# Will this change to a Trainium2 kernel pass its check?

The kernel runs 3 model parts in a row (pythia1b, helium, granmoe) on the 8 cores of one Trainium2 chip. It is written with Tile and Bass and kept as a source tree under src/, which a build step joins into one file. The check builds it, runs it in the instruction-level simulator with the race detector on, and compares the outputs with a reference. The source before the change passes.

## The change

~~~diff
--- a/src/common/exchange.py
+++ b/src/common/exchange.py
@@ -2,11 +2,11 @@
 from concourse.replica_groups import get_dma_mask_from_physical, logical_to_physical_core_id
 from src.common.order import Mark
 from src.common.shapes import CORES, OWN
-NODE_CORES = 128
+NODE_CORES, ALL_ENGINES = 128, 16
 class Port:
     def __init__(self, k, name):
         self.arrived, self.sent = (k.tc.alloc_semaphore(f"{kind}_{name}") for kind in ("arrived", "sent"))
-        self.total, self.to_root = 0, False
+        self.total, self.own = 0, k.pool.remote_dma_broadcast_local_sem_inc
 def _open(k, name, after):
     port = k.ports[name] = Port(k, name)
     k.hold(k.pool, *after)
@@ -28,23 +28,21 @@
                 k.pool.remote_dma(to(rank), source, port.arrived, port.sent, root.pnc, root.rid, mask)
             if rank:
                 k.pool.sem_inc(port.arrived, sum(_engines(r) for r in range(CORES)) * len(transfers))
-        for port, (_, transfers, _) in zip(ports, jobs):
-            k.pool.wait_ge(port.sent, _engines(rank) * len(transfers))
+            if _engines(rank) < ALL_ENGINES:
+                k.pool.sem_inc(port.sent, (ALL_ENGINES - _engines(rank)) * len(transfers))
         assert mask.bit_count() == _engines(rank)
     for port, (name, transfers, _) in zip(ports, jobs):
-        port.total = sum(_engines(r) for r in range(CORES)) * len(transfers)
-        port.to_root = True
+        port.total, port.own = sum(_engines(r) for r in range(CORES)) * len(transfers), ALL_ENGINES * len(transfers)
         k.ports[name] = port
 def all_sent(k):
-    for name, port in k.ports.items():
-        if not port.to_root:
-            k.hold(k.pool, sent(k, name))
+    for name in k.ports:
+        k.hold(k.pool, sent(k, name))
 def _engines(rank):
-    return 16 if rank < CORES // 2 else 8
+    return ALL_ENGINES if rank < CORES // 2 else 8
 def arrival(k, name):
     return Mark(k.ports[name].arrived, k.ports[name].total, None)
 def sent(k, name):
-    return Mark(k.ports[name].sent, k.pool.remote_dma_broadcast_local_sem_inc, None)
+    return Mark(k.ports[name].sent, k.ports[name].own, None)
 def signal(k, name, *after):
     port = _open(k, name, after)
     inst = k.pool.remote_sem_update_broadcast(port.arrived, port.sent)
--- a/src/granmoe/plan.py
+++ b/src/granmoe/plan.py
@@ -6,10 +6,10 @@
     ("k_past", "act", 36864, (ROWS, SEQS, LANES * HEAD), BF16, "front", "up"),
     ("v_stage", "w3", 28672, (ROWS, SEQS, LANES * HEAD), BF16, "gate_up", "gate_up"),
     ("v_past", "w3", 16384, (NEW + 1, LANES, SEQS * HEAD), BF16, "gate_up", "decode"),
-    ("g_wq", "act", 27648, (P, TILES, 2 * HEAD), BF16, "front", "up"),
-    ("g_wk", "act", 29696, (P, TILES, HEAD), BF16, "front", "up"),
-    ("g_wv", "act", 30720, (P, TILES, HEAD), BF16, "front", "up"),
-    ("f_tmp", "act", 31744, (P, 2, TILES * HEAD), F32, "front", "up"),
+    ("g_wq", "act", 49152, (P, TILES, 2 * HEAD), BF16, "front", "attend"),
+    ("g_wk", "act", 51200, (P, TILES, HEAD), BF16, "front", "attend"),
+    ("g_wv", "act", 52224, (P, TILES, HEAD), BF16, "front", "attend"),
+    ("f_tmp", "act", 53248, (P, 2, TILES * HEAD), F32, "front", "attend"),
     ("g_wo", "w2", 28672, (P, 2, 1024), BF16, "gate_up", "final"),
     ("keys_t", "act", 49152, (P, PAIRS, COLUMNS), BF16, "up", "decode"),
     ("f_q", "act", 57984, (P, TILES, 2, 2 * HEAD), BF16, "front", "decode"),
--- a/src/granmoe/prepare.py
+++ b/src/granmoe/prepare.py
@@ -33,8 +33,7 @@
     k.hold(k.pool, k.keys_made)
     k.keys_repeated = k.done("pool", k.pool.tensor_copy(k.a["keys_t"][:, :, PAST:], k.a["keys_t"][:, :, : COLUMNS - PAST]))
 def clear_parts(k):
-    k.hold(k.pool, k.gate_up_done, k.joined[-1], k.now("pool"))
-    k.parts_cleared = k.done("pool", k.pool.memset(k.a["recv_z"], 0.0))
+    k.parts_cleared = k.done("dve", k.dve.memset(k.a["recv_z"], 0.0))
 def sort_values(k, lanes):
     k.hold(k.dve, k.loaded["v_stage"])
     if LANES - 1 in lanes:
@@ -44,23 +43,24 @@
         k.values_made = k.done("dve", k.dve.tensor_copy(k.a["v_past"][:ROWS, lane].rearrange("p (b e) -> p b e", b=SEQS), source))
 def _turned(k, w, out):
     by_cos, by_sin = (k.a["f_tmp"][:, n, :].rearrange("p (d h e) -> p d h e", d=TILES, h=2) for n in range(2))
+    k.hold(k.dve, k.now("dve"))
     for n, product in enumerate((by_cos, by_sin)):
         trig = k.a["g_trig"][:, n, :].unsqueeze(1).unsqueeze(1).broadcast_to([P, TILES, 2, 32])
-        last = k.pool.tensor_tensor(product, w.rearrange("p d (h e) -> p d h e", h=2), trig, ALU.mult)
-    k.settle("pool", last)
+        yield k.done("dve", k.dve.tensor_tensor(product, w.rearrange("p d (h e) -> p d h e", h=2), trig, ALU.mult))
     c, s = by_cos, by_sin
-    k.pool.tensor_tensor(c[:, :, 0, :], c[:, :, 0, :], s[:, :, 1, :], ALU.subtract)
-    k.settle("pool", k.pool.tensor_tensor(c[:, :, 1, :], c[:, :, 1, :], s[:, :, 0, :], ALU.add))
-    k.hold(k.pool, _gained(k, k.a["f_tmp"][:, 0, :].rearrange("p (d m) -> p d m", d=TILES), out))
+    k.hold(k.dve, k.now("dve"))
+    yield k.done("dve", k.dve.tensor_tensor(c[:, :, 0, :], c[:, :, 0, :], s[:, :, 1, :], ALU.subtract))
+    yield k.done("dve", k.dve.tensor_tensor(c[:, :, 1, :], c[:, :, 1, :], s[:, :, 0, :], ALU.add))
+    k.hold(k.dve, k.now("dve"))
+    yield from _gained(k, k.a["f_tmp"][:, 0, :].rearrange("p (d m) -> p d m", d=TILES), out)
 def _gained(k, w, out):
     gain = k.a["gains"][:, GAIN_G : GAIN_G + TILES].unsqueeze(2).broadcast_to([P, TILES, HEAD])
     for copy in range(2):
-        last = k.pool.tensor_tensor(out[:, :, copy * HEAD : (copy + 1) * HEAD], w, gain, ALU.mult)
-    return k.done("pool", last)
+        yield k.done("dve", k.dve.tensor_tensor(out[:, :, copy * HEAD : (copy + 1) * HEAD], w, gain, ALU.mult))
 def fold_weights(k):
-    k.hold(k.pool, k.gains_made, k.loaded["g_wq"], k.loaded["g_wk"], k.loaded["g_wv"])
+    k.hold(k.dve, k.gains_made, k.small["rest"].now(), k.loaded["g_wq"], k.loaded["g_wk"], k.loaded["g_wv"])
     for g in range(2):
-        _turned(k, k.a["g_wq"][:, :, g * HEAD : (g + 1) * HEAD], k.a["f_q"][:, :, g, :])
-    _turned(k, k.a["g_wk"], k.a["f_k"])
-    _gained(k, k.a["g_wv"], k.a["f_v"])
+        yield from _turned(k, k.a["g_wq"][:, :, g * HEAD : (g + 1) * HEAD], k.a["f_q"][:, :, g, :])
+    yield from _turned(k, k.a["g_wk"], k.a["f_k"])
+    yield from _gained(k, k.a["g_wv"], k.a["f_v"])
 
--- a/src/helium/body.py
+++ b/src/helium/body.py
@@ -1,8 +1,9 @@
 from src.common.exchange import arrival, sent
 from src.common.fold import rows_from_tiles
+from src.granmoe import prepare
 from src.helium import down, gate_up, norm
 from src.pythia1b import finish
-FOLD_AT = (4, 5)
+FOLD_AT = (3, 4)
 def gate_and_up(k):
     k.act.preload_act_table_set("natural_log_exp_and_others")
     k.joined, k.squared = [None] * 7, [None, None]
@@ -31,6 +32,7 @@
         k.hold(engine, sent(k, "part_b"))
     banks = {d: 4 + n % 4 for n, d in enumerate(tiles)}
     if 0 in banks:
+        prepare.clear_parts(k)
         for d in (0, 1):
             down.product(k, d, banks[d], range(6))
     for d in tiles:
--- a/src/pythia1b/prompt.py
+++ b/src/pythia1b/prompt.py
@@ -1,5 +1,6 @@
 from src.common import vectors
 from src.common.shapes import P
+from src.granmoe import prepare
 from src.pythia1b import attend, mlp, norm, project, rope, spread
 UP_BANKS = (6, 1, 0, 2, 3, 4, 1, 0)
 def warm(k, count, bank=0):
@@ -64,8 +65,12 @@
     for f in (6, 7):
         mlp.gelu(k, f, 1, UP_BANKS[f], filled[f])
 def down_second_half(k):
+    steps = prepare.fold_weights(k)
     for d in range(16):
         bank = 4 + d % 4
         mlp.keep_part(k, d, "send_b", bank, mlp.down(k, d, 1, bank))
+        if d > 1:
+            for _ in range(1 + d % 2):
+                next(steps, None)
     k.parts_b = (k.now("act"), k.now("dve"))
 
--- a/src/schedule.py
+++ b/src/schedule.py
@@ -18,7 +18,7 @@
         section.finish("w_o w_down", k.down_a_done)
         section.finish("x w_v w_q w_k h_a h_m", k.up_done)
         section.finish("w_gate", k.gate_up_done)
-        section.finish("g_wq g_wk g_wv f_tmp bias_raw", k.now("pool"))
+        section.finish("bias_raw", k.now("pool"))
         k.hold(k.sp, arrival(k, "part_h1"))
         store.rows_landed(k, section, "rows_b", "rows_b")
         store.rows_landed(k, section, "rows_a", "rows_a")
@@ -45,10 +45,8 @@
     prompt.attention_and_up(k)
     k.hold(k.pool, k.softmax_done)
     project.clear(k)
-    prepare.fold_weights(k)
-    exchange.signal(k, "folded", k.now("pool"))
     prompt.down_second_half(k)
-    exchange.scatter_parts(k, "part_b", "send_b", "recv_b", *k.parts_b, arrival(k, "folded"))
+    exchange.scatter_parts(k, "part_b", "send_b", "recv_b", *k.parts_b)
     second.turn_keys(k)
     exchange.signal(k, "turned", k.keys_read)
     prepare.repeat_keys(k)
@@ -66,7 +64,6 @@
     rows_b = exchange.rows_job(k, "rows_b", "piece_b", "rows_b", k.piece_b, arrival(k, "part_a"))
     rows_a = exchange.rows_job(k, "rows_a", "piece_a", "rows_a", k.piece_a)
     exchange.to_root(k, [rows_b, rows_a])
-    prepare.clear_parts(k)
     k.shared = {}
     h_body.down_tiles(k, range(8))
     exchange.gather(k, "x", k.a["send_x"], k.a["recv_x"], *k.shared.values(), arrival(k, "gated"), k.parts_cleared)
~~~

## Review

The diff moves the g_wq, g_wk, g_wv and f_tmp tiles in src/granmoe/plan.py to offsets 49152 to 53248, where keys_t is also declared at 49152. Which tiles share those bytes of "act", and over which phases does the plan declare each of them live?

~~~text
$ cat -n src/granmoe/plan.py | sed -n '1,60p'
1	from src.common.arena import BF16, F32
2	from src.common.shapes import P
3	from src.granmoe.config import COLUMNS, HEAD, LANES, NEW, PADDED, PAIRS, ROWS, SEQS, TILES
4	SMALL = 8192
5	BUFFERS = [
6	    ("k_past", "act", 36864, (ROWS, SEQS, LANES * HEAD), BF16, "front", "up"),
7	    ("v_stage", "w3", 28672, (ROWS, SEQS, LANES * HEAD), BF16, "gate_up", "gate_up"),
8	    ("v_past", "w3", 16384, (NEW + 1, LANES, SEQS * HEAD), BF16, "gate_up", "decode"),
9	    ("g_wq", "act", 27648, (P, TILES, 2 * HEAD), BF16, "front", "up"),
10	    ("g_wk", "act", 29696, (P, TILES, HEAD), BF16, "front", "up"),
11	    ("g_wv", "act", 30720, (P, TILES, HEAD), BF16, "front", "up"),
12	    ("f_tmp", "act", 31744, (P, 2, TILES * HEAD), F32, "front", "up"),
13	    ("g_wo", "w2", 28672, (P, 2, 1024), BF16, "gate_up", "final"),
14	    ("keys_t", "act", 49152, (P, PAIRS, COLUMNS), BF16, "up", "decode"),
15	    ("f_q", "act", 57984, (P, TILES, 2, 2 * HEAD), BF16, "front", "decode"),
16	    ("f_k", "act", 62080, (P, TILES, 2 * HEAD), BF16, "front", "decode"),
17	    ("f_v", "act", 64128, (P, TILES, 2 * HEAD), BF16, "front", "decode"),
18	    ("recv_z", "w1", 45056, (P, 8, 256), BF16, "hdown", "final"),
19	    ("g_trig", "const", 3264, (P, 2, 32), BF16, "front", "final"),
20	    ("parity", "const", 2816, (P, PAIRS, 2, 2), F32, "front", "final"),
21	    ("pick_new", "const", 3008, (NEW + 1, P), BF16, "front", "final"),
22	    ("g_x", "const", 3392, (P, TILES, PADDED), BF16, "up", "decode"),
23	    ("g_sq", "w1", SMALL + 512, (P, TILES, SEQS), BF16, "hdown", "decode"),
24	    ("g_root", "w1", SMALL + 896, (P, SEQS), F32, "hdown", "decode"),
25	    ("g_mask", "w1", SMALL + 992, (P, PAIRS, 2, 2), F32, "hdown", "decode"),
26	    ("g_q", "w1", SMALL + 1184, (P, PAIRS, 2, 2), BF16, "hdown", "decode"),
27	    ("g_ktmp", "w1", SMALL + 1280, (P, PAIRS, 2), F32, "hdown", "decode"),
28	    ("g_v", "w1", SMALL + 1376, (P, SEQS), F32, "hdown", "decode"),
29	    ("g_top", "w1", SMALL + 1472, (P, 2, 48), F32, "hdown", "decode"),
30	    ("g_diff", "w1", SMALL + 1856, (P, LANES, 48), F32, "hdown", "decode"),
31	    ("g_p", "w1", SMALL + 2624, (P, LANES, 48), BF16, "hdown", "decode"),
32	    ("g_tmp", "w1", SMALL + 3008, (P, 3, 48), F32, "hdown", "decode"),
33	    ("g_mix", "const", 3904, (P, 16, 2, 2), BF16, "up", "decode"),
34	    ("g_part", "w1", SMALL + 3584, (P, 256), BF16, "hdown", "decode"),
35	    ("g_rows", "w1", SMALL + 4096, (P, 256), F32, "hdown", "final"),
36	    ("g_out", "w1", SMALL + 5120, (P, 256), BF16, "hdown", "final"),
37	]
~~~

Lines 9 to 12 of src/granmoe/plan.py show the old offsets of the four tiles, 27648 to 31744; the diff moves them to 49152 and up, where keys_t starts (line 14, declared from "up"); sizes and phase order are still to be read. Which other tiles lie in "act", what order have the phases, and where are keys_t, f_tmp, recv_z and the g_w tiles used?

~~~text
$ grep -rnE '"act", [0-9A-Z]|PHASES|"front", *"|keys_t|f_tmp|recv_z|g_w[qkv]\b|^(TILES|HEAD|PAIRS|COLUMNS|LANES|SEQS)' src
src/main.py:9:COLUMNS, ROWS, VECTOR, HEADS = (None, ALL), (ALL, None), (ALL,), (None, ALL, None, None)
src/schedule.py:21:        section.finish("g_wq g_wk g_wv f_tmp bias_raw", k.now("pool"))
src/schedule.py:81:    z = ("z", [(lambda rank: k.a["recv_z"][:, rank, :], k.a["g_part"])], (k.part_z,))
src/common/arena.py:6:PHASES = ("front", "qk", "attend", "up", "down_b", "down_a", "fold", "gate_up", "hdown", "decode", "final")
src/common/arena.py:15:        self.span = range(PHASES.index(first), PHASES.index(last) + 1)
src/common/consts.py:9:    ("ident", "const", 1856, (P, P), BF16, "front", "final"),
src/common/consts.py:10:    ("ones", "const", 2112, (P, P), BF16, "front", "final"),
src/common/consts.py:11:    ("causal", "const", 2368, (P, P), BF16, "front", "final"),
src/common/consts.py:12:    ("turn", "const", 2624, (64, 64), BF16, "front", "final"),
src/common/consts.py:13:    ("eps", "const", 2752, (P, 1), F32, "front", "final"),
src/common/consts.py:14:    ("eps_ln", "const", 2784, (P, 1), F32, "front", "final"),
src/common/shapes.py:7:TILES = 16
src/pythia1b/norm.py:3:COLUMNS = 2048
src/pythia1b/config.py:1:HEADS = 8
src/pythia1b/config.py:2:HEAD = 256
src/pythia1b/config.py:8:LANES = 8
src/pythia1b/plan.py:4:    ("x", "w1", 0, (P, 3, 2048), BF16, "front", "front"),
src/pythia1b/plan.py:5:    ("w_v", "w1", 12288, (P, 2, 2048), BF16, "front", "qk"),
src/pythia1b/plan.py:6:    ("w_q", "w1", 20480, (P, 2, 2048), BF16, "front", "qk"),
src/pythia1b/plan.py:7:    ("w_k", "w1", 28672, (P, 2, 2048), BF16, "front", "qk"),
src/pythia1b/plan.py:8:    ("h_a", "w1", 36864, (P, TILES, T), BF16, "front", "qk"),
src/pythia1b/plan.py:9:    ("h_m", "w1", 49152, (P, TILES, T), BF16, "front", "up"),
src/pythia1b/plan.py:10:    ("w_up", "w2", 0, (P, 2, 8192), BF16, "front", "up"),
src/pythia1b/plan.py:11:    ("w_o", "w3", 0, (P, 2, 2048), BF16, "front", "down_a"),
src/pythia1b/plan.py:12:    ("w_down", "w3", 8192, (P, 8, 2048), BF16, "front", "down_a"),
src/pythia1b/plan.py:13:    ("hid", "act", 0, (P, 8, T), BF16, "attend", "down_a"),
src/pythia1b/plan.py:14:    ("q_t", "act", 6144, (P, 2, T), BF16, "qk", "attend"),
src/pythia1b/plan.py:15:    ("k_t", "act", 7680, (P, 2, T), BF16, "qk", "attend"),
src/pythia1b/plan.py:16:    ("junk", "act", 12288, (P, 2048), BF16, "front", "front"),
src/pythia1b/plan.py:17:    ("v_r", "act", 13824, (P, 3, OWN), BF16, "qk", "attend"),
src/pythia1b/plan.py:18:    ("probs", "act", 11520, (P, 3, T), BF16, "attend", "attend"),
src/pythia1b/plan.py:19:    ("probs_t", "act", 9216, (P, 3, T), BF16, "attend", "attend"),
src/pythia1b/plan.py:20:    ("mix_t", "act", 15360, (P, 2, T), BF16, "attend", "down_a"),
src/pythia1b/plan.py:21:    ("rope_tab", "act", 16896, (64, 2, T), BF16, "front", "attend"),
src/pythia1b/plan.py:22:    ("rope_tmp", "act", 18432, (64, 2, T), F32, "qk", "attend"),
src/pythia1b/plan.py:23:    ("send_b", "act", 21504, (P, TILES, HALF), BF16, "down_b", "fold"),
src/pythia1b/plan.py:24:    ("recv_b", "act", 27648, (P, 8, 2 * HALF), BF16, "down_b", "fold"),
src/pythia1b/plan.py:25:    ("send_a", "act", 6144, (P, TILES, HALF), BF16, "down_a", "gate_up"),
src/pythia1b/plan.py:26:    ("recv_a", "act", 33792, (P, 8, 2 * HALF), BF16, "down_b", "gate_up"),
src/pythia1b/plan.py:27:    ("own_b", "act", 12288, (P, 2, HALF), BF16, "fold", "hdown"),
(103 lines in all)
~~~

The list stopped at 40 of 103 lines, so not all uses were shown; it gave the phase order in src/common/arena.py and recv_b in "act" at 27648, where g_wq lay. The src/schedule.py hunk drops a signal and four names from a finish. Where do fold, keys_t, section loads and the peer collectives stand in the schedule?

~~~text
$ cat -n src/schedule.py | sed -n '1,80p'
1	from src.common import consts, exchange, store, vectors
2	from src.common.exchange import arrival
3	from src.granmoe import body as g_body
4	from src.granmoe import finish as g_finish
5	from src.granmoe import load as g_load
6	from src.granmoe import prepare, project
7	from src.helium import body as h_body
8	from src.helium import load as h_load
9	from src.pythia1b import finish, load, prompt, second
10	def run(k):
11	    with k.open("constants", ends=("pool",)):
12	        consts.emit(k)
13	        prepare.constants(k)
14	    with k.open("stack") as section:
15	        layer_one(k)
16	        layer_two(k)
17	        layer_three(k)
18	        section.finish("w_o w_down", k.down_a_done)
19	        section.finish("x w_v w_q w_k h_a h_m", k.up_done)
20	        section.finish("w_gate", k.gate_up_done)
21	        section.finish("g_wq g_wk g_wv f_tmp bias_raw", k.now("pool"))
22	        k.hold(k.sp, arrival(k, "part_h1"))
23	        store.rows_landed(k, section, "rows_b", "rows_b")
24	        store.rows_landed(k, section, "rows_a", "rows_a")
25	    store.prompt_rows(k, 1, "rows_b")
26	    store.prompt_rows(k, 0, "rows_a")
27	    with k.open("final") as section:
28	        store.rows_landed(k, section, "rows_h", "rows_h")
29	        g_finish.fold(k, 1)
30	        exchange.all_sent(k)
31	    store.helium_rows(k)
32	    store.decoded(k)
33	def layer_one(k):
34	    vectors.load_gains(k)
35	    k.stream.feed(load.prompt(k))
36	    projections = load.projections(k)
37	    k.stream.feed(projections[:1], k.loaded["x0"])
38	    k.stream.feed(projections[1:2], k.loaded["x1"])
39	    k.stream.feed(projections[2:] + load.up(k))
40	    vectors.load_rest(k)
41	    k.stream.feed(load.out(k) + g_load.projections(k) + g_load.past(k, "k_past", "k_past"))
42	    prompt.front(k)
43	    prompt.projections(k)
44	    k.stream.feed(h_load.gate(k) + h_load.up_low(k), k.k_filled)
45	    prompt.attention_and_up(k)
46	    k.hold(k.pool, k.softmax_done)
47	    project.clear(k)
48	    prepare.fold_weights(k)
49	    exchange.signal(k, "folded", k.now("pool"))
50	    prompt.down_second_half(k)
51	    exchange.scatter_parts(k, "part_b", "send_b", "recv_b", *k.parts_b, arrival(k, "folded"))
52	    second.turn_keys(k)
53	    exchange.signal(k, "turned", k.keys_read)
54	    prepare.repeat_keys(k)
55	    second.up_first_half(k, range(second.BEFORE))
56	    k.folded_b = finish.fold_on_pe(k, 1, "recv_b", "own_b", 4, arrival(k, "part_b"))
57	    exchange.gather(k, "y", exchange.flat(k.a["own_b"]), k.a["recv_y"], *k.folded_b, arrival(k, "turned"))
58	    second.up_first_half(k, range(second.BEFORE, 8))
59	    k.stream.feed(h_load.up_high(k) + h_load.down(k), arrival(k, "y"), exchange.sent(k, "y"), k.up_done)
60	    second.down_first_half(k)
61	    k.stream.feed(g_load.past(k, "v_past", "v_stage") + g_load.output(k), k.down_a_done)
62	    exchange.scatter_parts(k, "part_a", "send_a", "recv_a", *k.parts_a)
63	def layer_two(k):
64	    h_body.gate_and_up(k)
65	    exchange.signal(k, "gated", k.gate_up_done, k.piece_a)
66	    rows_b = exchange.rows_job(k, "rows_b", "piece_b", "rows_b", k.piece_b, arrival(k, "part_a"))
67	    rows_a = exchange.rows_job(k, "rows_a", "piece_a", "rows_a", k.piece_a)
68	    exchange.to_root(k, [rows_b, rows_a])
69	    prepare.clear_parts(k)
70	    k.shared = {}
71	    h_body.down_tiles(k, range(8))
72	    exchange.gather(k, "x", k.a["send_x"], k.a["recv_x"], *k.shared.values(), arrival(k, "gated"), k.parts_cleared)
73	    h_body.down_tiles(k, range(8, 16, 2))
74	    prepare.sort_values(k, (0, 1))
75	    exchange.scatter_lane(k, "part_h0", "send_h", 0, "recv_h0", *k.parts_h)
76	    h_body.down_tiles(k, range(9, 16, 2))
77	    prepare.sort_values(k, (2, 3))
78	    exchange.scatter_lane(k, "part_h1", "send_h", 1, "recv_h1", *k.parts_h)
79	def layer_three(k):
80	    g_body.decode(k)
~~~

The hunk of src/granmoe/prepare.py moves the fold to the vector engine as a generator and drops holds from clear_parts. What do the functions before it do with keys_t, and which holds do they carry?

~~~text
$ cat -n src/granmoe/prepare.py | sed -n '1,68p'
1	from src.common.consts import diagonal
2	from src.common.kit import ALU
3	from src.common.shapes import P
4	from src.granmoe.config import COLUMNS, HEAD, LANES, NEW, PAST, ROWS, SEQS, TILES
5	from src.pythia1b.plan import GAIN_G
6	GROUP = 3
7	def constants(k):
8	    parity, pick = k.a["parity"], k.a["pick_new"]
9	    k.settle("pool", k.pool.memset(parity, 0.0))
10	    k.settle("pool", k.pool.memset(parity[0:64, :, 0, :], 1.0))
11	    k.settle("pool", k.pool.memset(parity[64:128, :, 1, :], 1.0))
12	    k.settle("pool", k.pool.memset(pick, 0.0))
13	    k.settle("pool", diagonal(k, pick, NEW, 1.0, step=0))
14	def transpose_keys(k, group, bank):
15	    k.bank(bank)
16	    k.hold(k.pe, k.loaded["k_past"])
17	    out = k.a.bf16(bank, P, GROUP, LANES, ROWS)
18	    for g in range(GROUP):
19	        for lane in range(LANES):
20	            for parity in range(2):
21	                b = 2 * (group * GROUP + g) + parity
22	                keys = k.a["k_past"][:, b, HEAD * lane : HEAD * (lane + 1)]
23	                half = out[HEAD * parity : HEAD * (parity + 1), g, lane, :]
24	                last = k.pe.transpose(half, keys, k.a["ident"][:ROWS, :ROWS])
25	    k.keys_read = k.done("pe", last)
26	    return k.keys_read
27	def keep_keys(k, group, bank, transposed):
28	    k.hold(k.dve, transposed)
29	    pairs = k.a["keys_t"][:, group * GROUP : (group + 1) * GROUP, :PAST]
30	    k.keys_made = k.done("dve", k.dve.tensor_copy(pairs, k.a.bf16(bank, P, GROUP, PAST)))
31	    k.release(bank, k.keys_made)
32	def repeat_keys(k):
33	    k.hold(k.pool, k.keys_made)
34	    k.keys_repeated = k.done("pool", k.pool.tensor_copy(k.a["keys_t"][:, :, PAST:], k.a["keys_t"][:, :, : COLUMNS - PAST]))
35	def clear_parts(k):
36	    k.hold(k.pool, k.gate_up_done, k.joined[-1], k.now("pool"))
37	    k.parts_cleared = k.done("pool", k.pool.memset(k.a["recv_z"], 0.0))
38	def sort_values(k, lanes):
39	    k.hold(k.dve, k.loaded["v_stage"])
40	    if LANES - 1 in lanes:
41	        k.settle("dve", k.dve.memset(k.a["v_past"][64 : NEW + 1, LANES - 1, :], 0.0))
42	    for lane in lanes:
43	        source = k.a["v_stage"].rearrange("p b (l e) -> p l b e", l=LANES)[:, lane]
44	        k.values_made = k.done("dve", k.dve.tensor_copy(k.a["v_past"][:ROWS, lane].rearrange("p (b e) -> p b e", b=SEQS), source))
45	def _turned(k, w, out):
46	    by_cos, by_sin = (k.a["f_tmp"][:, n, :].rearrange("p (d h e) -> p d h e", d=TILES, h=2) for n in range(2))
47	    for n, product in enumerate((by_cos, by_sin)):
48	        trig = k.a["g_trig"][:, n, :].unsqueeze(1).unsqueeze(1).broadcast_to([P, TILES, 2, 32])
49	        last = k.pool.tensor_tensor(product, w.rearrange("p d (h e) -> p d h e", h=2), trig, ALU.mult)
50	    k.settle("pool", last)
51	    c, s = by_cos, by_sin
52	    k.pool.tensor_tensor(c[:, :, 0, :], c[:, :, 0, :], s[:, :, 1, :], ALU.subtract)
53	    k.settle("pool", k.pool.tensor_tensor(c[:, :, 1, :], c[:, :, 1, :], s[:, :, 0, :], ALU.add))
54	    k.hold(k.pool, _gained(k, k.a["f_tmp"][:, 0, :].rearrange("p (d m) -> p d m", d=TILES), out))
55	def _gained(k, w, out):
56	    gain = k.a["gains"][:, GAIN_G : GAIN_G + TILES].unsqueeze(2).broadcast_to([P, TILES, HEAD])
57	    for copy in range(2):
58	        last = k.pool.tensor_tensor(out[:, :, copy * HEAD : (copy + 1) * HEAD], w, gain, ALU.mult)
59	    return k.done("pool", last)
60	def fold_weights(k):
61	    k.hold(k.pool, k.gains_made, k.loaded["g_wq"], k.loaded["g_wk"], k.loaded["g_wv"])
62	    for g in range(2):
63	        _turned(k, k.a["g_wq"][:, :, g * HEAD : (g + 1) * HEAD], k.a["f_q"][:, :, g, :])
64	    _turned(k, k.a["g_wk"], k.a["f_k"])
65	    _gained(k, k.a["g_wv"], k.a["f_v"])
~~~

src/schedule.py lines 48 to 56 place the fold ahead of the part_b scatter and of turn_keys; the old "folded" signal gated that scatter. src/granmoe/prepare.py line 30 copies into keys_t on the vector engine. Which other "act" and "w1" tiles share the changed bytes, and where are turn_keys, keep_keys, f_q, f_k, f_v and gains_made?

~~~text
$ grep -rnE '^    \("(recv_y|own_a|piece_|rows_|w_gate|w_up_|w_lo|w_hi|wide|bias|gains|sum|send_x|recv_x|send_h|recv_h|h_|gate|up_|joined|hid_|g_b|y_|part|raw|scale|tmp|mid|prod|norm)[a-z_0-9]*", "(act|w1)"|transpose_keys|keep_keys|turn_keys|a\["(f_q|f_k|f_v|recv_z|keys_t)"\]|gains_made =|small\[' src
src/schedule.py:52:    second.turn_keys(k)
src/schedule.py:81:    z = ("z", [(lambda rank: k.a["recv_z"][:, rank, :], k.a["g_part"])], (k.part_z,))
src/common/vectors.py:6:    count = k.small["gains"]
src/common/vectors.py:14:    count, raw = k.small["rest"], k.a["bias_raw"]
src/common/vectors.py:28:    k.hold(k.pe, k.small["gains"].now())
src/common/vectors.py:40:    k.gains_made = k.done("act", last)
src/common/vectors.py:44:    k.hold(k.pool, k.small["rest"].now())
src/pythia1b/rope.py:6:    k.hold(k.pe, k.small["rest"].now())
src/pythia1b/plan.py:8:    ("h_a", "w1", 36864, (P, TILES, T), BF16, "front", "qk"),
src/pythia1b/plan.py:9:    ("h_m", "w1", 49152, (P, TILES, T), BF16, "front", "up"),
src/pythia1b/plan.py:28:    ("own_a", "act", 13440, (P, 2, HALF), BF16, "fold", "gate_up"),
src/pythia1b/plan.py:30:    ("recv_y", "act", 39936, (P, 8, 2 * HALF), BF16, "down_b", "decode"),
src/pythia1b/plan.py:31:    ("piece_b", "act", 16896, (96, 2, OWN), BF16, "fold", "gate_up"),
src/pythia1b/plan.py:32:    ("piece_a", "act", 17920, (96, 2, OWN), BF16, "fold", "gate_up"),
src/pythia1b/finish.py:8:    k.hold(k.pe, k.small["rest"].now())
src/pythia1b/second.py:7:def turn_keys(k):
src/pythia1b/second.py:8:    transposed = [prepare.transpose_keys(k, group, bank) for group, bank in enumerate(KEY_BANKS)]
src/pythia1b/second.py:10:        prepare.keep_keys(k, group, bank, transposed[group])
src/granmoe/project.py:41:    for slot, w in enumerate((k.a["f_q"][:, :, 0, :], k.a["f_q"][:, :, 1, :], k.a["f_k"], k.a["f_v"])):
src/granmoe/project.py:52:    k.key_ready = k.done("dve", k.dve.tensor_tensor(k.a["keys_t"][:, :, PAST], k.a["g_ktmp"][:, :, 0], k.a["g_ktmp"][:, :, 1], ALU.add))
src/granmoe/finish.py:20:        last = k.pe.matmul(out, k.a["ident"], k.a["recv_z"][:, r, :], start=r == 0, stop=r == CORES - 1)
src/granmoe/prepare.py:14:def transpose_keys(k, group, bank):
src/granmoe/prepare.py:27:def keep_keys(k, group, bank, transposed):
src/granmoe/prepare.py:29:    pairs = k.a["keys_t"][:, group * GROUP : (group + 1) * GROUP, :PAST]
src/granmoe/prepare.py:34:    k.keys_repeated = k.done("pool", k.pool.tensor_copy(k.a["keys_t"][:, :, PAST:], k.a["keys_t"][:, :, : COLUMNS - PAST]))
src/granmoe/prepare.py:37:    k.parts_cleared = k.done("pool", k.pool.memset(k.a["recv_z"], 0.0))
src/granmoe/prepare.py:63:        _turned(k, k.a["g_wq"][:, :, g * HEAD : (g + 1) * HEAD], k.a["f_q"][:, :, g, :])
src/granmoe/prepare.py:64:    _turned(k, k.a["g_wk"], k.a["f_k"])
src/granmoe/prepare.py:65:    _gained(k, k.a["g_wv"], k.a["f_v"])
src/granmoe/attend.py:16:            keys = k.a["keys_t"][:, pair, ROWS * lane : ROWS * lane + P]
src/helium/plan.py:5:    ("w_gate", "w1", 0, (P, 8, 2 * HIDDEN), BF16, "attend", "gate_up"),
src/helium/plan.py:6:    ("h_up_lo", "w1", 28160, (P, 5, 2 * HIDDEN), BF16, "attend", "gate_up"),
src/helium/plan.py:7:    ("h_up_hi", "w1", 49152, (P, 3, 2 * HIDDEN), BF16, "down_a", "gate_up"),
src/helium/plan.py:9:    ("h_sq", "act", 21504, (P, 8, 2, HALF), BF16, "gate_up", "gate_up"),
src/helium/plan.py:10:    ("h_in", "act", 27648, (P, TILES, HALF), BF16, "gate_up", "gate_up"),
src/helium/plan.py:11:    ("h_hid", "act", 0, (P, 7, HALF), BF16, "gate_up", "hdown"),
src/helium/plan.py:12:    ("h_root", "act", 2688, (P, HALF), F32, "gate_up", "gate_up"),
src/helium/plan.py:13:    ("h_tmp0", "act", 3456, (P, 2, HALF), F32, "gate_up", "gate_up"),
src/helium/plan.py:14:    ("h_tmp1", "act", 68224, (P, 2, HALF), F32, "gate_up", "gate_up"),
src/helium/plan.py:15:    ("send_h", "act", 21504, (P, TILES, HALF), BF16, "hdown", "decode"),
(46 lines in all)
~~~

The schedule calls second.turn_keys directly after part_b, and keep_keys overwrites from 49152, where the moved fold tiles end up. In what order do turn_keys and the following up projection issue their copies?

~~~text
$ cat -n src/pythia1b/second.py | sed -n '1,50p'
1	from src.common.exchange import arrival
2	from src.granmoe import prepare
3	from src.helium import norm
4	from src.pythia1b import mlp
5	BEFORE = 5
6	KEY_BANKS = (4, 5, 6, 7)
7	def turn_keys(k):
8	    transposed = [prepare.transpose_keys(k, group, bank) for group, bank in enumerate(KEY_BANKS)]
9	    for group, bank in enumerate(KEY_BANKS):
10	        prepare.keep_keys(k, group, bank, transposed[group])
11	def up_first_half(k, tiles):
12	    for f in tiles:
13	        mlp.gelu(k, f, 0, f % 4, mlp.up(k, f, 0, f % 4))
14	    k.up_done = k.now("pe")
15	def down_first_half(k):
16	    for d in range(16):
17	        bank = d % 4
18	        if d == 13:
19	            k.hold(k.dve, arrival(k, "y"))
20	            k.h_in_ready = [norm.scale_input(k, n) for n in range(4)]
21	        mlp.keep_part(k, d, "send_a", bank, mlp.down(k, d, 0, bank))
22	    k.parts_a = (k.now("act"), k.now("dve"))
23	    k.down_a_done = k.now("pe")
~~~

The src/helium/body.py hunk puts clear_parts, now without a hold, into down_tiles ahead of the first products. Which waits and vector-engine work stand before it, who reads the bytes of recv_z at w1 45056 during gate_up, and what does FOLD_AT steer?

~~~text
$ cat -n src/helium/body.py | sed -n '1,60p'
1	from src.common.exchange import arrival, sent
2	from src.common.fold import rows_from_tiles
3	from src.helium import down, gate_up, norm
4	from src.pythia1b import finish
5	FOLD_AT = (4, 5)
6	def gate_and_up(k):
7	    k.act.preload_act_table_set("natural_log_exp_and_others")
8	    k.joined, k.squared = [None] * 7, [None, None]
9	    k.hold(k.act, arrival(k, "y"), sent(k, "part_b"))
10	    k.h_in_ready += [norm.scale_input(k, d) for d in range(4, 16)]
11	    for half in range(2):
12	        norm.squares(k, half)
13	    for f in range(7):
14	        banks = (2 * (f % 2), 2 * (f % 2) + 1)
15	        gated, upped = gate_up.product(k, "w_gate", f, banks[0]), gate_up.product(k, "h_up", f, banks[1])
16	        if f == 0:
17	            norm.root(k, 3)
18	            k.act.preload_act_table_set("silu_and_others")
19	        gate_up.join(k, f, banks, gated, upped)
20	        if f == 1:
21	            k.piece_b = rows_from_tiles(k, "own_b", "piece_b", 6, *k.folded_b)
22	        if f == FOLD_AT[0]:
23	            opened = finish.residual(k, 0, 4)
24	            k.hold(k.dve, arrival(k, "part_a"))
25	        if f in FOLD_AT:
26	            folded = finish.fold_lane(k, FOLD_AT.index(f), "recv_a", "own_a", 4, opened)
27	    k.piece_a = rows_from_tiles(k, "own_a", "piece_a", 4, folded)
28	    k.gate_up_done = k.now("pe")
29	def down_tiles(k, tiles):
30	    for engine in (k.act, k.dve):
31	        k.hold(engine, sent(k, "part_b"))
32	    banks = {d: 4 + n % 4 for n, d in enumerate(tiles)}
33	    if 0 in banks:
34	        for d in (0, 1):
35	            down.product(k, d, banks[d], range(6))
36	    for d in tiles:
37	        down.keep_part(k, d, banks[d], down.product(k, d, banks[d], range(6, 7) if d < 2 else range(7)))
38	    k.parts_h = (k.now("act"), k.now("dve"))
~~~

The src/common/exchange.py hunk drops the wait on port.sent, tops it up with sem_inc and lets all_sent wait for the to_root ports too. How do _open, scatter_parts, gather and to_root count, and who else increments or waits on sent?

~~~text
$ cat -n src/common/exchange.py | sed -n '1,80p'
1	from concourse.libnrt import PhysicalAddress
2	from concourse.replica_groups import get_dma_mask_from_physical, logical_to_physical_core_id
3	from src.common.order import Mark
4	from src.common.shapes import CORES, OWN
5	NODE_CORES = 128
6	class Port:
7	    def __init__(self, k, name):
8	        self.arrived, self.sent = (k.tc.alloc_semaphore(f"{kind}_{name}") for kind in ("arrived", "sent"))
9	        self.total, self.to_root = 0, False
10	def _open(k, name, after):
11	    port = k.ports[name] = Port(k, name)
12	    k.hold(k.pool, *after)
13	    return port
14	def _send(k, name, out, in_, after, **pattern):
15	    port = _open(k, name, after)
16	    inst = k.pool.remote_dma_broadcast_einops(out, in_, port.arrived, port.sent, **pattern)
17	    port.total = inst.ins.remote_sem_inc()
18	def to_root(k, jobs):
19	    ports = [Port(k, name) for name, _, _ in jobs]
20	    for arm in k.pool.switch_core_id(n=NODE_CORES):
21	        rank = arm.logical % CORES
22	        root = PhysicalAddress.from_phys(logical_to_physical_core_id(arm.logical - rank))
23	        mask = get_dma_mask_from_physical(arm.pa.phys, root.phys)
24	        for port, (_, transfers, after) in zip(ports, jobs):
25	            for mark in after:
26	                k.pool.wait_ge(mark.sem, mark.value)
27	            for to, source in transfers:
28	                k.pool.remote_dma(to(rank), source, port.arrived, port.sent, root.pnc, root.rid, mask)
29	            if rank:
30	                k.pool.sem_inc(port.arrived, sum(_engines(r) for r in range(CORES)) * len(transfers))
31	        for port, (_, transfers, _) in zip(ports, jobs):
32	            k.pool.wait_ge(port.sent, _engines(rank) * len(transfers))
33	        assert mask.bit_count() == _engines(rank)
34	    for port, (name, transfers, _) in zip(ports, jobs):
35	        port.total = sum(_engines(r) for r in range(CORES)) * len(transfers)
36	        port.to_root = True
37	        k.ports[name] = port
38	def all_sent(k):
39	    for name, port in k.ports.items():
40	        if not port.to_root:
41	            k.hold(k.pool, sent(k, name))
42	def _engines(rank):
43	    return 16 if rank < CORES // 2 else 8
44	def arrival(k, name):
45	    return Mark(k.ports[name].arrived, k.ports[name].total, None)
46	def sent(k, name):
47	    return Mark(k.ports[name].sent, k.pool.remote_dma_broadcast_local_sem_inc, None)
48	def signal(k, name, *after):
49	    port = _open(k, name, after)
50	    inst = k.pool.remote_sem_update_broadcast(port.arrived, port.sent)
51	    port.total = inst.ins.remote_sem_inc()
52	def flat(ap):
53	    return ap.rearrange("p a b -> p (a b)")
54	def scatter_parts(k, name, send, recv, *after):
55	    _send(k, name, k.a[recv], flat(k.a[send]), after, rearrange="R p (S f) -> S p R f")
56	def scatter_lane(k, name, send, lane, recv, *after):
57	    tiles = k.a[send].rearrange("p (i j) t -> p j i t", j=2)[:, lane]
58	    _send(k, name, k.a[recv], tiles, after, rearrange="R p S t -> S p R t")
59	def gather(k, name, mine, every, *after):
60	    _send(k, name, every, mine, after, repeat="R p f -> S p R f")
61	def rows_job(k, name, piece, rows, *after):
62	    def half(n):
63	        return lambda rank: k.a[rows][:, n, rank * OWN : (rank + 1) * OWN]
64	    return name, [(half(n), k.a[piece][:, n, :]) for n in range(2)], after
~~~

Lines read so far show recv_z at w1 45056 meeting h_up_lo, cleared in down_tiles behind a sent("part_b") hold; part_b losing "folded"; fold steps preceding keep_keys on the vector engine; piece_a and piece_b sends losing their wait. Which other "act" tiles share the changed bytes, and where are join and keep_part?

~~~text
$ grep -rnE '"act", (1[6-9]|2[0-9]|3[0-3]|4[0-9]|5[0-9])[0-9]{3},|def (finish|hold|done|now|settle|bank|release|join|keep_part)\(' src
src/common/kit.py:21:    def hold(self, engine, *marks):
src/common/kit.py:23:    def done(self, engine, inst):
src/common/kit.py:25:    def settle(self, engine, inst):
src/common/kit.py:29:    def now(self, engine):
src/common/kit.py:31:    def bank(self, number):
src/common/kit.py:34:    def release(self, number, *marks):
src/common/order.py:14:    def now(self):
src/common/order.py:22:    def finish(self, names, *marks):
src/common/order.py:63:def hold(k, engine, marks):
src/pythia1b/mlp.py:34:def keep_part(k, d, send, bank, filled):
src/pythia1b/plan.py:21:    ("rope_tab", "act", 16896, (64, 2, T), BF16, "front", "attend"),
src/pythia1b/plan.py:22:    ("rope_tmp", "act", 18432, (64, 2, T), F32, "qk", "attend"),
src/pythia1b/plan.py:23:    ("send_b", "act", 21504, (P, TILES, HALF), BF16, "down_b", "fold"),
src/pythia1b/plan.py:24:    ("recv_b", "act", 27648, (P, 8, 2 * HALF), BF16, "down_b", "fold"),
src/pythia1b/plan.py:26:    ("recv_a", "act", 33792, (P, 8, 2 * HALF), BF16, "down_b", "gate_up"),
src/pythia1b/plan.py:29:    ("fold_tmp", "act", 20480, (P, HALF), F32, "fold", "gate_up"),
src/pythia1b/plan.py:31:    ("piece_b", "act", 16896, (96, 2, OWN), BF16, "fold", "gate_up"),
src/pythia1b/plan.py:32:    ("piece_a", "act", 17920, (96, 2, OWN), BF16, "fold", "gate_up"),
src/granmoe/plan.py:9:    ("g_wq", "act", 27648, (P, TILES, 2 * HEAD), BF16, "front", "up"),
src/granmoe/plan.py:10:    ("g_wk", "act", 29696, (P, TILES, HEAD), BF16, "front", "up"),
src/granmoe/plan.py:11:    ("g_wv", "act", 30720, (P, TILES, HEAD), BF16, "front", "up"),
src/granmoe/plan.py:12:    ("f_tmp", "act", 31744, (P, 2, TILES * HEAD), F32, "front", "up"),
src/granmoe/plan.py:14:    ("keys_t", "act", 49152, (P, PAIRS, COLUMNS), BF16, "up", "decode"),
src/granmoe/plan.py:15:    ("f_q", "act", 57984, (P, TILES, 2, 2 * HEAD), BF16, "front", "decode"),
src/helium/down.py:15:def keep_part(k, d, bank, filled):
src/helium/plan.py:9:    ("h_sq", "act", 21504, (P, 8, 2, HALF), BF16, "gate_up", "gate_up"),
src/helium/plan.py:10:    ("h_in", "act", 27648, (P, TILES, HALF), BF16, "gate_up", "gate_up"),
src/helium/plan.py:15:    ("send_h", "act", 21504, (P, TILES, HALF), BF16, "hdown", "decode"),
src/helium/plan.py:17:    ("recv_h0", "act", 27648, (P, 8, HALF), BF16, "hdown", "decode"),
src/helium/plan.py:18:    ("recv_h1", "act", 30720, (P, 8, HALF), BF16, "hdown", "decode"),
src/helium/plan.py:19:    ("recv_x", "act", 33792, (P, 8, 192), BF16, "hdown", "decode"),
src/helium/gate_up.py:20:def join(k, f, banks, gated, upped):
~~~

The listing showed recv_b spanning 27648 to 33792 against the old g_w tiles and f_tmp, and src/common/order.py defining hold and finish. The schedule hunk drops four names from section.finish. What does finish demand of a tile, and does hold bind the next instruction or the engine?

~~~text
$ cat -n src/common/order.py | sed -n '1,80p'
1	from typing import NamedTuple
2	ENGINES = ("pe", "act", "dve", "pool", "sp")
3	class Mark(NamedTuple):
4	    sem: object
5	    value: int
6	    section: str | None
7	class Count:
8	    def __init__(self, k, name, step=1):
9	        self.k, self.sem, self.step, self.value = k, k.tc.alloc_semaphore(name), step, 0
10	    def mark(self, inst):
11	        inst.then_inc(self.sem, self.step)
12	        self.value += self.step
13	        return self.now()
14	    def now(self):
15	        return Mark(self.sem, self.value, self.k.section.name)
16	class Bank:
17	    def __init__(self, number):
18	        self.number, self.free = number, ()
19	class Section:
20	    def __init__(self, k, name, ends):
21	        self.k, self.name, self.ends, self.finished = k, name, ends, {}
22	    def finish(self, names, *marks):
23	        for name in names.split():
24	            self.finished[name] = marks
25	    def __enter__(self):
26	        k = self.k
27	        assert k.section is None
28	        k.section, k.seen = self, {}
29	        for count in k.all_counts():
30	            count.value = 0
31	        for bank in k.banks:
32	            bank.free = ()
33	        k.a.touched.clear()
34	        k.loaded.clear()
35	        self.done = {}
36	        k.tc.no_sync_barrier()
37	        self.critical = k.tc.tile_critical(name=self.name, done=self.done)
38	        self.critical.__enter__()
39	        return self
40	    def __exit__(self, kind, value, trace):
41	        k = self.k
42	        if kind is None:
43	            self.list_done()
44	        k.section = None
45	        stop = self.critical.__exit__(kind, value, trace)
46	        if kind is None:
47	            k.tc.no_sync_barrier()
48	        return stop
49	    def list_done(self):
50	        k = self.k
51	        ends = [k.counts[name].now() for name in self.ends if k.counts[name].value]
52	        lists = {(m.sem, m.value): [] for marks in self.finished.values() for m in marks}
53	        free = {f"bank{b.number}": b.free for b in k.banks}
54	        for name in sorted(k.a.touched):
55	            marks = self.finished.get(name) or free.get(name) or ends
56	            for mark in marks:
57	                assert mark.section == self.name, f"{name}: finished at a mark of section {mark.section}"
58	                lists.setdefault((mark.sem, mark.value), []).append(k.a.whole(name))
59	        for c in k.all_counts():
60	            if c.value:
61	                lists.setdefault((c.sem, c.value), [])
62	        self.done.update(lists)
63	def hold(k, engine, marks):
64	    for mark in marks:
65	        if mark is None:
66	            continue
67	        assert mark.section in (None, k.section.name), f"a mark of section {mark.section} is waited for in {k.section.name}"
68	        key = (id(engine), id(mark.sem))
69	        if k.seen.get(key, 0) < mark.value:
70	            engine.wait_ge(mark.sem, mark.value)
71	            k.seen[key] = mark.value
~~~

The body.py hunk clears recv_z at w1 45056 before 45760, the end of h_up_lo if HIDDEN is 880, while the old hold on gate_up_done is dropped. On which engine does join run, and does it wait for the last h_up product?

~~~text
$ cat -n src/helium/gate_up.py | sed -n '1,45p'
1	from src.common.kit import ACT, ALU
2	from src.common.shapes import HALF, TILES, by_tile
3	from src.helium.config import tile_rows
4	def tile_of(k, name, d):
5	    block = d // 2
6	    if name == "w_gate":
7	        return by_tile(k.a[name])[:, d, :], k.loaded[f"w_gate{block // 2}"]
8	    if block < 5:
9	        return by_tile(k.a["h_up_lo"])[:, d, :], k.loaded[f"h_up_lo{int(block > 1)}"]
10	    return by_tile(k.a["h_up_hi"])[:, d - 10, :], k.loaded["h_up_hi0"]
11	def product(k, name, f, bank):
12	    rows = tile_rows(f)
13	    k.bank(bank)
14	    out = k.a.f32(bank, rows, HALF)
15	    for d in range(TILES):
16	        w, loaded = tile_of(k, name, d)
17	        k.hold(k.pe, k.h_in_ready[d], loaded)
18	        last = k.pe.matmul(out, w[:, 128 * f : 128 * f + rows], k.a["h_in"][:, d, :], start=d == 0, stop=d == TILES - 1)
19	    return k.done("pe", last)
20	def join(k, f, banks, gated, upped):
21	    rows, slot = tile_rows(f), f % 2
22	    tmp, root = k.a[f"h_tmp{slot}"][:rows], k.a["h_root"][:rows]
23	    k.hold(k.dve, gated, k.root_ready, k.joined[f - 2] if f > 1 else None)
24	    scaled = k.done("dve", k.dve.tensor_tensor(tmp[:, 0, :], k.a.f32(banks[0], rows, HALF), root, ALU.mult))
25	    k.release(banks[0], scaled)
26	    k.hold(k.act, scaled)
27	    silu = k.done("act", k.act.activation(tmp[:, 0, :], tmp[:, 0, :], ACT.Silu))
28	    k.hold(k.dve, upped)
29	    scaled = k.done("dve", k.dve.tensor_tensor(tmp[:, 1, :], k.a.f32(banks[1], rows, HALF), root, ALU.mult))
30	    k.release(banks[1], scaled)
31	    k.hold(k.dve, silu, scaled)
32	    k.joined[f] = k.done("dve", k.dve.tensor_tensor(k.a["h_hid"][:rows, f, :], tmp[:, 0, :], tmp[:, 1, :], ALU.mult))
~~~

join at lines 28 to 32 of src/helium/gate_up.py shows the vector engine waiting for the last h_up product; order.py shows hold emitting wait_ge. That closes recv_z's bytes against h_up_lo. keep_keys waits for transposed, not for the last fold steps on its own engine: do the docs treat same-engine overwrites as ordered, and mixed increments as races?

~~~text
$ grep -rnE '[Ss]ame[ -]engine|[Rr]ace detect|[Ss]emaphore race|[Dd]ata race|write[- ]after[- ]read|WAR\b|program order|in[- ]order|own engine|drain|pipelin' docs
(library or docs, not printed)
~~~

Open: does the unwaited pair of the last g_wv product and keep_keys fire?

## Verdict

1. The fold moves from pool to vector engine, onto bytes of keys_t (49152 on). Before, g_wv lay at 30720, clear of keys_t.
2. The fold has 3 x 6 + 2 = 20 steps; prompt.py takes 7 x 1 + 7 x 2 = 21. Step 20 follows keep_part of d 15, reads g_wv (52224 to 53248), and no hold of the vector engine in the lines read before keep_keys waits for it.
3. keep_keys (prepare.py 27-31) waits for transposed. second.py 7-10 uses banks 4 to 7, whose releases likely come from keep_part of d 12 to 15, earlier than step 20. With keys_t filling 49152 to 57984, group 1 likely takes 51360 to 53568, over g_wv. It overwrites what step 20 reads, guarded by issue order alone. gate_up.py line 23 waits on joined[f - 2] for such reuse. This weighs most; no printed line settles such a pair, so firing is likely, not proved.
4. recv_z over h_up_lo: closed, join waits for upped on the vector engine (gate_up.py 28).
5. recv_b without "folded": the listed act tiles in 27648 to 33792 from the early phases were the moved ones; no race seen.
6. sent: 8 + 8 or 16 increments per transfer meet own. A mixed-increment semaphore rule stays open, weighed low. In the listed act tiles nothing later covers piece_a or piece_b.
7. finish: without the names, ends apply (order.py 51-55); the default ends were not read.

Forecast: data race.

## The check

~~~text
tile_stack_pythia1b_helium_granmoe.py: 41 modules, 1446 lines
E   concourse.bass_interp.WorkerRaceCondition: Worker process crashed during simulation: 1 (exit code 1), 2 (exit code 1), 3 (exit code 1), 4 (exit code 1), 5 (exit code 1), 6 (exit code 1), 7 (exit code 1), 8 (exit code 1)
E   Worker 1 raised bass_rust.RaceCondition: Single-core race (core 0)
E   WRITE(timed_kernel/keys_t_1249) without proper synchronization with prior op READ(timed_kernel/f_tmp_943) which is DVE instruction #77, but this WRITE is only synchronized with DVE instructions through #75.
E   Prior Instruction I-1113 : DVE TensorTensor out=[dt.bfloat16@timed_kernel/f_k_1065_set+64:[[1024, 128], [128, 8], [1, 64]]] in=[dt.float32@timed_kernel/f_tmp_943_set:[[1024, 128], [1, 512]], dt.float32@timed_kernel/gains_319_set+80:[[88, 128], [1, 8], [0, 64]]] op=AluOpType.mult  update:S[count_dve]++1 layer=timed_kernel
E   Current Instruction I-1252 : DVE TensorCopy wait:S[count_pe]>=65 out=[dt.bfloat16@timed_kernel/keys_t_1249_set+1104:[[4416, 128], [368, 3], [1, 320]]] in=[dt.bfloat16@bank5_set:[[1024, 128], [1, 960]]]  update:S[count_dve]++1 layer=timed_kernel
E   Prior READ AP: PhysicalAccessPattern(ap=[[1024, 128], [1, 512]], offset=0, dtype=dt.float32, dynamic_ap_info=None, memref='timed_kernel/f_tmp_943', memsetref='timed_kernel/f_tmp_943_set', shape_register=None, bass_ap=None)
E   Current WRITE AP: PhysicalAccessPattern(ap=[[4416, 128], [368, 3], [1, 320]], offset=1104, dtype=dt.bfloat16, dynamic_ap_info=None, memref='timed_kernel/keys_t_1249', memsetref='timed_kernel/keys_t_1249_set', shape_register=None, bass_ap=None)
E   Shadow view of prior READ:714
E   Shadow view of current WRITE:1088
E   Prior Instruction Traceback:
E     File "test_sim_stack_pythia1b_helium_granmoe.py", line 1161, in test_tile_stack_pythia1b_helium_granmoe
E       _rtest()
E     File "test_sim_stack_pythia1b_helium_granmoe.py", line 867, in test_tile_stack_pythia1b_helium_granmoe
E       _ret = tile_stack_pythia1b_helium_granmoe_kernel(tc, ins, outs)
E     File "src/main.py:24, in tile_stack_pythia1b_helium_granmoe_kernel
E       schedule__run(k)
E     File "src/schedule.py:15, in schedule__run
E       schedule__layer_one(k)
E     File "src/schedule.py:48, in schedule__layer_one
E       pythia1b_prompt__down_second_half(k)
E     File "src/pythia1b/prompt.py:74, in pythia1b_prompt__down_second_half
E       next(steps, None)
E     File "src/granmoe/prepare.py:64, in granmoe_prepare__fold_weights
E       yield from granmoe_prepare___turned(k, k.a["g_wk"], k.a["f_k"])
E     File "src/granmoe/prepare.py:55, in granmoe_prepare___turned
E       yield from granmoe_prepare___gained(k, k.a["f_tmp"][:, 0, :].rearrange("p (d m) -> p d m", d=granmoe_config__TILES), out)
E     File "src/granmoe/prepare.py:59, in granmoe_prepare___gained
E       yield k.done("dve", k.dve.tensor_tensor(out[:, :, copy * granmoe_config__HEAD : (copy + 1) * granmoe_config__HEAD], w, gain, common_kit__ALU.mult))
E   Current Instruction Traceback:
E     File "test_sim_stack_pythia1b_helium_granmoe.py", line 1161, in test_tile_stack_pythia1b_helium_granmoe
E       _rtest()
E     File "test_sim_stack_pythia1b_helium_granmoe.py", line 867, in test_tile_stack_pythia1b_helium_granmoe
E       _ret = tile_stack_pythia1b_helium_granmoe_kernel(tc, ins, outs)
E     File "src/main.py:24, in tile_stack_pythia1b_helium_granmoe_kernel
E       schedule__run(k)
E     File "src/schedule.py:15, in schedule__run
E       schedule__layer_one(k)
E     File "src/schedule.py:50, in schedule__layer_one
E       pythia1b_second__turn_keys(k)
E     File "src/pythia1b/second.py:10, in pythia1b_second__turn_keys
...
E     File "src/granmoe/prepare.py:30, in granmoe_prepare__keep_keys
E       k.keys_made = k.done("dve", k.dve.tensor_copy(pairs, k.a.bf16(bank, common_shapes__P, granmoe_prepare__GROUP, granmoe_config__PAST)))
E   caused by RuntimeError: in instruction I-1252: OpDebugInfo(OpDebugInfoData { op_name: None, tensorizer_id: None, filename: Some("tile_stack_pythia1b_helium_granmoe.py"), lineno: Some(560), bass_funcname: Some("granmoe_prepare__keep_keys"), kernel_name: Some("test_tile_stack_pythia1b_helium_granmoe:timed_kernel"), 
E   (The other workers' errors are in this exception's `raised`, and on stderr.)
1 failed
~~~

## Finding the cause

The check reported the race on keys_t: keep_keys writes while synchronized with vector instructions only through #75, and #77 had read f_tmp; the reported pair is on f_tmp, not the open one on g_wv. A wait of the vector engine on itself may cure it. What do now, hold and release in src/common/kit.py return and accept?

~~~text
$ cat -n src/common/kit.py | sed -n '1,60p'
1	from concourse import mybir
2	from src.common.order import ENGINES, Bank, Count, Section, hold
3	from src.common.stream import Stream
4	ALU = mybir.AluOpType
5	ACT = mybir.ActivationFunctionType
6	class Kit:
7	    def __init__(self, tc, arena, ins, outs):
8	        self.tc, self.nc, self.a, self.ins, self.outs = tc, tc.nc, arena, ins, outs
9	        self.pe, self.act, self.dve = tc.nc.tensor, tc.nc.scalar, tc.nc.vector
10	        self.pool, self.sp = tc.nc.gpsimd, tc.nc.sync
11	        self.counts = {name: Count(self, "count_" + name) for name in ENGINES}
12	        self.banks = [Bank(b) for b in range(8)]
13	        self.section, self.seen = None, {}
14	        self.stream = Stream(self)
15	        self.small = {name: Count(self, "small_" + name, step=16) for name in ("gains", "rest")}
16	        self.loaded, self.ports = {}, {}
17	    def all_counts(self):
18	        return [*self.counts.values(), *self.stream.slots, *self.small.values()]
19	    def open(self, name, ends=("pe", "act", "dve")):
20	        return Section(self, name, ends)
21	    def hold(self, engine, *marks):
22	        hold(self, engine, marks)
23	    def done(self, engine, inst):
24	        return self.counts[engine].mark(inst)
25	    def settle(self, engine, inst):
26	        mark = self.done(engine, inst)
27	        self.hold(getattr(self, engine), mark)
28	        return mark
29	    def now(self, engine):
30	        return self.counts[engine].now()
31	    def bank(self, number):
32	        self.hold(self.pe, *self.banks[number].free)
33	        self.banks[number].free = ()
34	    def release(self, number, *marks):
35	        self.banks[number].free += marks
~~~

The message names the second f_k product of the fold and bank 5's copy as the pair, and src/pythia1b/prompt.py draws the steps after keep_part. On which engine does keep_part in src/pythia1b/mlp.py run for each d, and what does it release the bank with?

~~~text
$ cat -n src/pythia1b/mlp.py | sed -n '15,50p'
15	    return k.done("pe", last)
16	def gelu(k, f, half, bank, filled):
17	    k.hold(k.act, filled)
18	    out, bias = k.a.f32(bank, P, HALF), k.a["bias"][:, B_UP + f : B_UP + f + 1]
19	    hid = k.a["hid"][:, f, tokens_of(half)]
20	    k.hid_ready[half, f] = k.done("act", k.act.activation(hid, out, ACT.Gelu_apprx_tanh, bias=bias, scale=1.0))
21	    k.release(bank, k.hid_ready[half, f])
22	def down(k, d, half, bank):
23	    i, j = divmod(d, 2)
24	    k.bank(bank)
25	    out = k.a.f32(bank, P, HALF)
26	    parts = [("w_o", k.mixed, k.a["w_o"][:, e, :], k.a["mix_t"][:, e, tokens_of(half)]) for e in range(2)]
27	    for f in range(HID_TILES):
28	        parts.append((f"w_down{f // 2}", k.hid_ready[half, f], k.a["w_down"][:, f, :], k.a["hid"][:, f, tokens_of(half)]))
29	    for n, (name, ready, w, moving) in enumerate(parts):
30	        k.hold(k.pe, k.loaded[name], ready)
31	        cols = w.rearrange("p (i q j) -> p i j q", i=8, j=2)[:, i, j, :]
32	        last = k.pe.matmul(out, cols, moving, start=n == 0, stop=n == len(parts) - 1)
33	    return k.done("pe", last)
34	def keep_part(k, d, send, bank, filled):
35	    out = k.a.f32(bank, P, HALF)
36	    if d % 2:
37	        k.hold(k.dve, filled)
38	        kept = k.done("dve", k.dve.tensor_copy(k.a[send][:, d, :], out))
39	    else:
40	        k.hold(k.act, filled)
41	        kept = k.done("act", k.act.copy(k.a[send][:, d, :], out))
42	    k.release(bank, kept)
~~~

Lines 21 to 30 of src/common/kit.py showed now giving the current mark of an engine and hold taking it; lines 34 to 42 of src/pythia1b/mlp.py showed odd d copied on the vector engine. Does one wait on that engine's own count ahead of the keys_t copies clear the reported pair?

The message names keep_keys' copy for group 1 (keys_t offset 1104, bank 5), synchronized with the vector engine through #75, while #77, the second f_k product, reads f_tmp. The plan hunk moved f_tmp to 53248, under keys_t, and the prepare hunk moved the fold to the vector engine. keep_keys (prepare.py, hold of transposed) waits for the tensor engine, whose transposes in bank 5 waited for keep_part of d 13 (mlp.py lines 36 to 42). prompt.py draws two fold steps after that copy, steps 17 and 18 of 20, which are the f_k products. No wait of the vector engine ahead of the group 1 copy covers them or the two f_v products, so issue order alone protects the overwritten reads, and the detector does not count it.

~~~diff
--- a/src/pythia1b/second.py
+++ b/src/pythia1b/second.py
@@ -6,6 +6,7 @@
 KEY_BANKS = (4, 5, 6, 7)
 def turn_keys(k):
     transposed = [prepare.transpose_keys(k, group, bank) for group, bank in enumerate(KEY_BANKS)]
+    k.hold(k.dve, k.now("dve"))
     for group, bank in enumerate(KEY_BANKS):
         prepare.keep_keys(k, group, bank, transposed[group])
 def up_first_half(k, tiles):
~~~

The vector engine waits for its last fold product before the first copy into keys_t, so the race of keys_t with f_tmp and g_wv should be gone. The topped-up sent semaphores and the moved clearing of recv_z were not reached by the last run; the check likely passes.

~~~text
tile_stack_pythia1b_helium_granmoe.py: 41 modules, 1447 lines
Relative error of output 0 in the simulator: 4.123e-03
Relative error of output 1 in the simulator: 4.886e-03
Relative error of output 2 in the simulator: 4.886e-03
1 passed
~~~

## Why

The change moved f_tmp to 53248, inside the bytes of keys_t, and moved the fold to the vector engine. In down_second_half two f_k products follow keep_part of d 13, whose release of bank 5 is what keep_keys' group 1 copy indirectly waits for. The check reported RaceCondition: that write was synchronized with vector instructions only through #75, while #77, an f_k product, had read f_tmp. With one edit, a hold of the vector engine on k.now("dve") in turn_keys ahead of the copies, the check passed. The same hold covers the g_wv reads, so the runs do not isolate that overlap. In these runs, keep_keys' copy over bytes that a vector product had read failed where its waits reached only older vector instructions, and held once the vector engine waited for its own current count.

Read before the verdict: src/granmoe/plan.py:1-60, src/schedule.py:1-80, src/granmoe/prepare.py:1-68, src/pythia1b/second.py:1-50, src/helium/body.py:1-60, src/common/exchange.py:1-80, src/common/order.py:1-80, src/helium/gate_up.py:1-45.
